# Will this change to a Trainium2 kernel pass its check?

The kernel runs 3 model parts in a row (qwen306, citri, f5) on the 8 cores of one Trainium2 chip. It is written with Tile and Bass and kept as a source tree under src/, which a build step joins into one file. The check builds it, runs it in the instruction-level simulator with the race detector on, and compares the outputs with a reference. The source before the change passes.

## The change

~~~diff
--- a/src/citri/halo.py
+++ b/src/citri/halo.py
@@ -3,6 +3,7 @@
 from src.common.order import Section
 def edges(k):
     nc, q, t = k.nc, k.q, k.t
+    k.pid = nc.vector.partition_id()
     with Section(k, "citri_edges") as s:
         s.dve(nc.vector.memset(t["eA"][:], 0.0))
         m = s.dve(nc.vector.memset(t["eS"][:], 1.0))
@@ -18,7 +19,7 @@
     nc.vector.tensor_copy(xc[:, :, 4:68], q["y0T"][:, 0:6, 0:64])
     nc.vector.tensor_copy(xc[:, :, 76:92], q["y0T"][:, 0:6, 64:80])
     for at, slot, last in ((0, 0, 1), (68, 2, 0), (72, 8, 1), (92, 10, 0)):
-        src = t["eA"][:, bass.ds(k.pid_dve + slot, 1), 24 * last : 24 * last + 24]
+        src = t["eA"][:, bass.ds(k.pid + slot, 1), 24 * last : 24 * last + 24]
         m = s.dve(nc.vector.tensor_copy(xc[:, :, at : at + 4], src.rearrange("p o (k t) -> p (o k) t", k=6)))
     s.ends_at(m, xc, q["y0T"], t["eA"])
     return m
@@ -27,7 +28,7 @@
     s.dve.need(ready)
     for c0, slot in ((0, 0), (90, 10)):
         x = t["xc1"][:, :, c0 : c0 + 2]
-        flag = t["eA"][:, bass.ds(k.pid_dve + slot, 1), 48:49].to_broadcast([128, 6, 2])
+        flag = t["eA"][:, bass.ds(k.pid + slot, 1), 48:49].to_broadcast([128, 6, 2])
         m = s.dve(nc.vector.tensor_tensor(out=x, in0=x, in1=flag, op=k.alu.mult))
     s.ends_at(m, t["eA"])
     return m
--- a/src/common/kit.py
+++ b/src/common/kit.py
@@ -12,6 +12,4 @@
         self.arena = Arena(self.nc, stack)
         self.consts = Consts(self)
         self.stream = Stream(self)
-        self.pid = self.nc.sync.partition_id()
-        self.pid_dve = self.nc.vector.partition_id()
 
--- a/src/common/softmax.py
+++ b/src/common/softmax.py
@@ -2,21 +2,19 @@
 ALU, ACT, AX = mybir.AluOpType, mybir.ActivationFunctionType, mybir.AxisListType
 class RowStats:
     def __init__(self, ap, n):
-        self.nm, self.bias, self.total, self.rinv = (ap[:, n * i : n * i + n] for i in range(4))
-def softmax_rows(k, s, st, u, scores, p, written, p_free, scale=None):
-    nc = k.nc
+        self.nm, self.total, self.rinv = (ap[:, n * i : n * i + n] for i in range(3))
+def exp_rows(k, s, st, u, scores, p, written, p_free):
     col = lambda ap: ap[:, u : u + 1]
     s.dve.need(written)
-    m = s.dve(nc.vector.tensor_reduce(out=col(st.nm), in_=scores, axis=AX.X, op=ALU.max, negate=True))
-    bias = col(st.nm)
-    if scale is not None:
-        s.dve.need(m)
-        bias = col(st.bias)
-        m = s.dve(nc.vector.tensor_tensor(out=bias, in0=col(st.nm), in1=scale, op=ALU.mult))
+    m = s.dve(k.nc.vector.tensor_reduce(out=col(st.nm), in_=scores, axis=AX.X, op=ALU.max, negate=True))
     s.act.need(m, p_free)
-    read = s.act(nc.scalar.activation(p, scores, ACT.Exp, bias=bias, scale=1.0 if scale is None else scale, accum_out=col(st.total)))
-    s.dve.need(read)
-    m = s.dve(nc.vector.reciprocal(out=col(st.rinv), in_=col(st.total)))
-    s.pool.need(m)
-    return read, s.pool(nc.gpsimd.tensor_scalar(out=p, in0=p, scalar1=col(st.rinv), scalar2=None, op0=ALU.mult))
+    return s.act(k.nc.scalar.activation(p, scores, ACT.Exp, bias=col(st.nm), accum_out=col(st.total)))
+def normalize(k, s, st, u, blocks, ready):
+    nc, n = k.nc, len(blocks)
+    s.dve.need(*ready)
+    m = s.dve(nc.vector.reciprocal(out=st.rinv[:, u : u + n], in_=st.total[:, u : u + n]))
+    s.dve.need(m)
+    for j, p in enumerate(blocks):
+        m = s.dve(nc.vector.tensor_scalar(out=p, in0=p, scalar1=st.rinv[:, u + j : u + j + 1], scalar2=None, op0=ALU.mult))
+    return m
 
--- a/src/f5/attention.py
+++ b/src/f5/attention.py
@@ -1,7 +1,7 @@
 from concourse import mybir
 from src.common.exchange import all_gather, all_to_all
 from src.common.order import Section
-from src.common.softmax import RowStats, softmax_rows
+from src.common.softmax import RowStats, exp_rows, normalize
 from src.f5.config import KT, QT, SCALE, SHIFT_A, source
 from src.f5.norm import modulated
 from src.f5.setup import derived
@@ -62,11 +62,12 @@
                     bank = ar.bank(2 * (t % 2) + h)
                     s.pe.need(qk, v, read.get(u - 4))
                     m = s.pe(nc.tensor.matmul(bank, f["qkT"][64 * h : 64 * h + 64, 0, 128 * t : 128 * t + 128], f["qkT"][64 * h : 64 * h + 64, 1, :], start=True, stop=True))
-                    read[u], norm[u] = softmax_rows(k, s, st, u, bank, f["prob"][:, t % 2, h, :], m, turned.get(t - 2))
+                    read[u] = exp_rows(k, s, st, u, bank, f["prob"][:, t % 2, h, :], m, turned.get(t - 2))
             if 1 <= t <= QT:
                 i = t - 1
                 bank = ar.bank16(4 + i % 2)
-                s.pe.need(norm[2 * i], norm[2 * i + 1], back.get(i - 2))
+                norm[i] = normalize(k, s, st, 2 * i, [f["prob"][:, i % 2, h, :] for h in range(2)], [read[2 * i], read[2 * i + 1]])
+                s.pe.need(norm[i], back.get(i - 2))
                 for kt in range(QT):
                     for h in range(2):
                         m = nc.tensor.transpose(bank[:, 256 * kt + 128 * h : 256 * kt + 128 * h + 128], f["prob"][:, i % 2, h, 128 * kt : 128 * kt + 128], c.ident[:])
@@ -86,7 +87,7 @@
                     out[i] = s.act(nc.scalar.copy(dst, acc[64 * h : 64 * h + 64, 128 * h : 128 * h + 128]))
         s.ends_at(turned[3], f["prob"], f["qkT"], c.ident)
         s.ends_at(mixed[3], f["probT"], f["V"], ar.psum[2])
-        s.ends_at(norm[7], f["stat"])
+        s.ends_at(norm[3], f["stat"])
         s.ends_at(out[3], f["mS"], ar.psum[3])
         s.ends_at(read[7], ar.psum[0], ar.psum[1])
     all_to_all(k, [(f["mA"][:], f["mS"][:])], "R p S t -> S p R t")
--- a/src/qwen306/attention.py
+++ b/src/qwen306/attention.py
@@ -1,5 +1,5 @@
 from src.common.order import Section
-from src.common.softmax import RowStats, softmax_rows
+from src.common.softmax import RowStats, exp_rows, normalize
 from src.qwen306.config import A_TILES, B_TILES, TILES
 def place_of(q, i):
     if i in A_TILES:
@@ -10,7 +10,6 @@
 def attention(k):
     nc, q, c, ar = k.nc, k.q, k.consts, k.arena
     st = q["stat"]
-    rq = st[:, 32:56].rearrange("p (i h) -> p i h", h=3)
     rows = RowStats(st[:, 64:128], 16)
     tiles = [*A_TILES, *B_TILES]
     with Section(k, "qwen_attention") as s:
@@ -29,10 +28,11 @@
                         m = nc.tensor.matmul(pair[:, c0:c1], q["qkT"][:, h, 128 * i : 128 * i + 128], q["qkT"][:, 2, c0:c1], start=True, stop=not last)
                     m = s.pe(nc.tensor.matmul(pair[:, 128 * i : n * 128], c.ident[:], c.mask[:], start=False, stop=True))
                     p = q["prob"][:, t % 2, h, 0 : n * 128]
-                    exp[u], norm[u] = softmax_rows(k, s, rows, u, pair[:, 0 : n * 128], p, m, turned.get(t - 2), rq[:, i, h : h + 1])
+                    exp[u] = exp_rows(k, s, rows, u, pair[:, 0 : n * 128], p, m, turned.get(t - 2))
             if 1 <= t <= TILES:
                 i = tiles[t - 1]
-                s.pe.need(norm[2 * t - 2], norm[2 * t - 1])
+                norm[t - 1] = normalize(k, s, rows, 2 * t - 2, [q["prob"][:, (t - 1) % 2, h, 0 : (i + 1) * 128] for h in range(2)], [exp[2 * t - 2], exp[2 * t - 1]])
+                s.pe.need(norm[t - 1])
                 for b in range(0, i + 1, 4):
                     kts = range(b, min(b + 4, i + 1))
                     bank = ar.bank16(4 + b // 4)
@@ -41,10 +41,11 @@
                         for h in range(2):
                             m = nc.tensor.transpose(bank[:, 256 * (kt - b) + 128 * h : 256 * (kt - b) + 128 * h + 128], q["prob"][:, (t - 1) % 2, h, 128 * kt : 128 * kt + 128], c.ident[:])
                     turned[t - 1] = s.pe(m)
-                    mover = s.dve if b == 0 else s.act
+                    on_dve = b == 0 and t % 2 == 0
+                    mover = s.dve if on_dve else s.act
                     mover.need(turned[t - 1], mixed.get(t - 3))
                     dst, src = q["probT"][:, (t - 1) % 2, 256 * b : 256 * (kts[-1] + 1)], bank[:, 0 : 256 * len(kts)]
-                    back[t - 1, b] = mover(nc.vector.tensor_copy(dst, src) if b == 0 else nc.scalar.copy(dst, src))
+                    back[t - 1, b] = mover(nc.vector.tensor_copy(dst, src) if on_dve else nc.scalar.copy(dst, src))
             if t >= 2:
                 i = tiles[t - 2]
                 s.pe.need(back[t - 2, 0], back.get((t - 2, 4)), out.get(t - 4))
@@ -57,7 +58,7 @@
                 out[t - 2] = s.act(nc.scalar.copy(dst, acc.rearrange("p (h s t) -> p s h t", h=2, s=ns)))
         s.ends_at(turned[7], q["prob"], q["qkT"], c.ident, c.mask)
         s.ends_at(mixed[7], q["probT"], q["V"], ar.psum[2])
-        s.ends_at(norm[15], st)
+        s.ends_at(norm[7], st)
         s.ends_at(exp[15], ar.psum[0], ar.psum[1])
         s.ends_at(out[7], q["mixS"], ar.psum[3])
 
--- a/src/qwen306/oproj.py
+++ b/src/qwen306/oproj.py
@@ -5,9 +5,10 @@
 ALU, ACT = mybir.AluOpType, mybir.ActivationFunctionType
 def own_x(k):
     nc, x, xo = k.nc, k.ins["qwen306_x"], k.q["xo"]
-    nc.sync.dma_start(out=xo[0:64, :], in_=x[bass.ds(k.pid * 64 + 384, 64), :])
+    pid = nc.sync.partition_id()
+    nc.sync.dma_start(out=xo[0:64, :], in_=x[bass.ds(pid * 64 + 384, 64), :])
     for j, tile in enumerate((7, 0, 1, 2)):
-        nc.sync.dma_start(out=xo[64 + 16 * j : 80 + 16 * j, :], in_=x[bass.ds(k.pid * 16 + 128 * tile, 16), :])
+        nc.sync.dma_start(out=xo[64 + 16 * j : 80 + 16 * j, :], in_=x[bass.ds(pid * 16 + 128 * tile, 16), :])
 def oproj(k):
     nc, q, c, ar = k.nc, k.q, k.consts, k.arena
     with Section(k, "qwen_oproj") as s:
--- a/src/qwen306/plan.py
+++ b/src/qwen306/plan.py
@@ -6,8 +6,8 @@
     "ropeA": (20480, [P, 8, 2, 128], BF16),
     "ropeB": (24576, [P, 8, 2, 128], BF16),
     "cos": (32768, [P, 8, 64], BF16),
-    "sin": (33792, [P, 8, 128], BF16),
-    "gain": (35840, [P, 4, 128], BF16),
+    "sin": (33792, [P, 8, 64], BF16),
+    "gain": (35840, [P, 256], BF16),
     "qk": (36864, [P, 2, 384], BF16),
     "t1": (38400, [P, 2, 384], BF16),
     "t2": (39936, [P, 2, 384], BF16),
--- a/src/qwen306/qkv.py
+++ b/src/qwen306/qkv.py
@@ -2,13 +2,7 @@
 from src.common.order import Section
 from src.qwen306.config import D, EPS, HEAD, KT, SCALE, TILES
 ALU, ACT = mybir.AluOpType, mybir.ActivationFunctionType
-def table(k, s, j):
-    q, i, src, kind = k.q, 4 * (j // 4), j // 2 % 2, j % 2
-    wide = lambda ap, n, c: ap.rearrange("p (i c e) -> p i c e", i=n, c=c).to_broadcast([128, 4, 2, 64])
-    out = q["ropeB" if src else "ropeA"][:, i : i + 4, kind, :].rearrange("p i (c e) -> p i c e", c=2)
-    f = q["sin"][:, i : i + 4, :].rearrange("p i (c e) -> p i c e", c=2) if src else wide(q["cos"][:, i : i + 4, :].rearrange("p i e -> p (i e)"), 4, 1)
-    return s.pool(k.nc.gpsimd.tensor_tensor(out=out, in0=wide(q["gain"][:, 2 * kind + src, :], 1, 2), in1=f, op=ALU.mult))
-def rope(k, s, i, rk, ready, free):
+def rope(k, s, i, r, ready, free):
     nc, q = k.nc, k.q
     qk, t1, t2, rop = (q[n][:, i % 2, :] for n in ("qk", "t1", "t2", "rop"))
     a, b = q["ropeA"][:, i], q["ropeB"][:, i]
@@ -22,21 +16,19 @@
     s.dve.need(m, free)
     m = s.dve(nc.vector.tensor_tensor(out=rop, in0=t1, in1=t2, op=ALU.add))
     s.dve.need(m, ready)
-    return s.dve(nc.vector.tensor_scalar(out=rop[:, 256:384], in0=rop[:, 256:384], scalar1=rk, scalar2=SCALE, op0=ALU.mult, op1=ALU.mult))
+    for h in range(3):
+        x = rop[:, 128 * h : 128 * h + 128]
+        m = s.dve(nc.vector.tensor_scalar(out=x, in0=x, scalar1=r[:, h : h + 1], scalar2=SCALE if h == 2 else None, op0=ALU.mult, **({"op1": ALU.mult} if h == 2 else {})))
+    return m
 def qkv(k):
     nc, q, c, ar = k.nc, k.q, k.consts, k.arena
     st = q["stat"]
-    ssx, ex, rx, ee = (st[:, 8 * i : 8 * i + 8] for i in range(4))
+    ssx, ex, rx, eex = (st[:, 8 * i : 8 * i + 8] for i in range(4))
     ssh = st[:, 32:56].rearrange("p (i h) -> p i h", h=3)
     with Section(k, "qwen_qkv") as s:
         item, loaded = k.stream.use(s, "wqkv")
         w = item.t[:].rearrange("p (k n) -> p k n", k=8)
         pe_t, pe_q, pe_r, ev_t, ev_q, roped, ev_r, rstd = ([None] * 8 for _ in range(8))
-        for kind in (0, 2):
-            for e in (0, 64):
-                nc.gpsimd.tensor_copy(q["gain"][:, kind + 1, 64 - e : 128 - e], q["gain"][:, kind, e : e + 64])
-        s.pool.need(s.pool(nc.gpsimd.tensor_scalar(out=q["sin"][:, :, 0:64], in0=q["sin"][:, :, 64:128], scalar1=-1.0, scalar2=None, op0=ALU.mult)))
-        tab = [table(k, s, j) for j in range(4)]
         for t in range(TILES + 2):
             if t < TILES:
                 i = t
@@ -45,19 +37,14 @@
                 for kk in range(KT):
                     m = nc.tensor.transpose(xt[:, 128 * kk : 128 * kk + 128], q[f"xin{i}"][:, 128 * kk : 128 * kk + 128], c.ident[:])
                 pe_t[i] = s.pe(m)
-                mover = s.act if i % 2 == 0 else s.dve
-                mover.need(pe_t[i], pe_q[i - 2] if i > 1 else None)
-                out = q["xT"][:, i % 2].rearrange("p k n -> p (k n)")
-                ev_t[i] = mover(nc.scalar.copy(out, xt) if i % 2 == 0 else nc.vector.tensor_copy(out, xt))
-                a = s.dve(nc.vector.scalar_tensor_tensor(out=q["junkx"][:], in0=q[f"xin{i}"][:], scalar=1.0, in1=q[f"xin{i}"][:], op0=ALU.mult, op1=ALU.mult, accum_out=ssx[:, i : i + 1]))
+                s.dve.need(pe_t[i], pe_q[i - 2] if i > 1 else None)
+                ev_t[i] = s.dve(nc.vector.tensor_copy(q["xT"][:, i % 2].rearrange("p k n -> p (k n)"), xt))
+                s.act.need(rstd[i - 1] if i else None)
+                a = s.act(nc.scalar.activation(q["junkx"][:], q[f"xin{i}"][:], ACT.Square, accum_out=ssx[:, i : i + 1]))
                 s.dve.need(a)
                 a = s.dve(nc.vector.tensor_scalar(out=ex[:, i : i + 1], in0=ssx[:, i : i + 1], scalar1=1.0 / D, scalar2=EPS, op0=ALU.mult, op1=ALU.add))
-                s.dve.need(a)
-                eps = s.dve(nc.vector.tensor_scalar(out=ee[:, i : i + 1], in0=ex[:, i : i + 1], scalar1=EPS, scalar2=None, op0=ALU.mult))
                 s.pool.need(a)
                 rstd[i] = s.pool(nc.gpsimd.tensor_tensor(out=rx[:, i : i + 1], in0=ex[:, i : i + 1], in1=c.minus_half[:], op=ALU.pow))
-                if i < 4:
-                    tab.append(table(k, s, 4 + i))
             if 1 <= t <= TILES:
                 i = t - 1
                 s.pe.need(ev_t[i], ev_q[i - 2] if i > 1 else None)
@@ -73,11 +60,13 @@
                 s.act.need(rstd[i])
                 ev_q[i] = s.act(nc.scalar.activation(q["V"][:, i, :], acc[:, 384:512], ACT.Identity, scale=rx[:, i : i + 1]))
                 s.dve.need(sums)
-                m = s.dve(nc.vector.tensor_scalar(out=ssh[:, i, :], in0=ssh[:, i, :], scalar1=1.0 / HEAD, scalar2=ee[:, i : i + 1], op0=ALU.mult, op1=ALU.add))
+                ee = s.dve(nc.vector.tensor_scalar(out=eex[:, i : i + 1], in0=ex[:, i : i + 1], scalar1=EPS, scalar2=None, op0=ALU.mult))
+                s.dve.need(ee)
+                m = s.dve(nc.vector.tensor_scalar(out=ssh[:, i, :], in0=ssh[:, i, :], scalar1=1.0 / HEAD, scalar2=eex[:, i : i + 1], op0=ALU.mult, op1=ALU.add))
                 s.pool.need(m)
                 m = s.pool(nc.gpsimd.tensor_tensor(out=ssh[:, i, :], in0=ssh[:, i, :], in1=c.minus_half[:].to_broadcast([128, 3]), op=ALU.pow))
-                s.dve.need(moved, tab[4 * (i // 4) + 3])
-                roped[i] = rope(k, s, i, ssh[:, i, 2:3], m, pe_r[i - 2] if i > 1 else None)
+                s.dve.need(moved)
+                roped[i] = rope(k, s, i, ssh[:, i, :], m, pe_r[i - 2] if i > 1 else None)
             if t >= 2:
                 i = t - 2
                 s.pe.need(roped[i], ev_r[i - 2] if i > 1 else None)
@@ -90,7 +79,6 @@
         k.stream.free(s, "wqkv", pe_q[7])
         for i in range(TILES):
             s.ends_at(roped[i], q[f"xin{i}"])
-        s.ends_at(tab[7], q["cos"], q["sin"], q["gain"])
         s.ends_at(pe_q[7], q["xT"], ar.psum[0])
         s.ends_at(roped[7], *(q[n] for n in ("qk", "ropeA", "ropeB", "t1", "t2", "junk", "junkx", "stat")), c.minus_half)
         s.ends_at(pe_r[7], q["rop"], c.ident)
--- a/src/qwen306/start.py
+++ b/src/qwen306/start.py
@@ -7,26 +7,33 @@
     load_x = lambda s, i: s.dma(k.loads[i], q[f"xin{i}"][:], x[128 * i : 128 * (i + 1), :])
     with Section(k, "qwen_start") as s:
         ident = c.build(s)
-        rows = c.load_rows(s, k.loads[8], {"g_a": ins["qwen306_g_a"], "g_m": ins["qwen306_g_m"]}, 0)
+        rows = c.load_rows(s, k.loads[8], {n: ins[f"qwen306_{n}"] for n in ("g_a", "g_qn", "g_kn", "g_m")}, 0)
         xin = [load_x(s, 0)]
         item = k.stream.pump(s, "wqkv", (nc.sync, nc.scalar, nc.scalar))
+        load = lambda sem, out, src: s.dma(k.loads[sem], out, src.rearrange("(i p) f -> p i f", p=128), nc.scalar)
+        cs, sn = load(10, q["cos"][:], ins["qwen306_cos"]), load(11, q["sin"][:], ins["qwen306_sin"])
         xin += [load_x(s, i) for i in range(1, 8)]
-        load = lambda sem, out, src: s.dma(k.loads[sem], out, src, nc.scalar)
-        cs = load(10, q["cos"][:], ins["qwen306_cos"].rearrange("(i p) f -> p i f", p=128))
-        sn = load(11, q["sin"][:, :, 64:128], ins["qwen306_sin"].rearrange("(i p) f -> p i f", p=128))
-        for j, name in enumerate(("qwen306_g_qn", "qwen306_g_kn")):
-            gain = load(9, q["gain"][:, 2 * j, :], ins[name][:].unsqueeze(0).to_broadcast([128, 128]))
         for i in range(8):
             s.ends_at(xin[i], q[f"xin{i}"])
-        s.ends_at(gain, q["gain"])
-        s.ends_at(cs, q["cos"])
-        s.ends_at(sn, q["sin"])
         cols = c.turn_rows(s, 0, 6, (ident, rows))
+        gain = k.arena.bank(7)[:, 0:256]
+        for j, n in enumerate(("g_qn", "g_kn")):
+            m = nc.tensor.matmul(gain[:, 128 * j : 128 * j + 128], *reversed(c.bias_row(n, 0, 128)), start=True, stop=True)
+        s.act.need(s.pe(m))
+        g = s.act(nc.scalar.copy(q["gain"][:], gain))
+        s.dve.need(g, cs, sn)
+        for kind in range(2):
+            wide = lambda e: q["gain"][:, 128 * kind + e : 128 * kind + e + 64].unsqueeze(1).to_broadcast([128, 8, 64])
+            for e in (0, 64):
+                nc.vector.tensor_tensor(out=q["ropeA"][:, :, kind, e : e + 64], in0=q["cos"][:], in1=wide(e), op=ALU.mult)
+            nc.vector.scalar_tensor_tensor(out=q["ropeB"][:, :, kind, 0:64], in0=q["sin"][:], scalar=-1.0, in1=wide(64), op0=ALU.mult, op1=ALU.mult)
+            m = s.dve(nc.vector.tensor_tensor(out=q["ropeB"][:, :, kind, 64:128], in0=q["sin"][:], in1=wide(0), op=ALU.mult))
+        s.ends_at(m, q["gain"], q["cos"], q["sin"], q["ropeA"], q["ropeB"])
         w = item.t[:].rearrange("p (k n) -> p k n", k=8)
         s.dve.need(item.mark, cols)
         for kk in range(8):
             scaled = s.dve(nc.vector.tensor_scalar(out=w[:, kk, :], in0=w[:, kk, :], scalar1=c.col("g_a", kk), scalar2=None, op0=ALU.mult))
-        s.ends_at(scaled, item.t)
+        s.ends_at(scaled, item.t, k.arena.psum[3])
     k.stream.fill("wo3")
 def vectors(k):
     ins, c = k.ins, k.consts
~~~

## Review

Nothing has been read yet beyond the change itself. This call is to list the files of the source tree, so that the places for Section and Consts can be found. Which files does src hold?

~~~text
$ wc -l src/*
    1 src/NAME
  206 src/build.py
   10 src/citri/config.py
   58 src/citri/gate.py
   33 src/citri/halo.py
  104 src/citri/mix.py
   49 src/citri/plan.py
   30 src/common/arena.py
   73 src/common/consts.py
    9 src/common/exchange.py
   16 src/common/kit.py
   24 src/common/norm.py
   45 src/common/order.py
   21 src/common/softmax.py
   44 src/common/stream.py
   92 src/f5/attention.py
    9 src/f5/config.py
   70 src/f5/mlp.py
   24 src/f5/norm.py
   51 src/f5/plan.py
   63 src/f5/setup.py
   54 src/main.py
   62 src/qwen306/attention.py
    9 src/qwen306/config.py
   65 src/qwen306/mlp.py
   54 src/qwen306/oproj.py
   49 src/qwen306/plan.py
   98 src/qwen306/qkv.py
   37 src/qwen306/start.py
 1460 total
~~~

The listing shows src/common/order.py at 45 lines. This call reads src/common/order.py. How does Section create waits, and what do need, ends_at and the engine wrappers do?

~~~text
$ cat -n src/common/order.py | sed -n '1,45p'
1	from typing import NamedTuple
2	class Mark(NamedTuple):
3	    lane: object
4	    n: int
5	class Lane:
6	    def __init__(self, engine, sem):
7	        self.engine, self.sem, self.n, self.seen = engine, sem, 0, {}
8	    def __call__(self, inst):
9	        inst.then_inc(self.sem, 1)
10	        self.n += 1
11	        return Mark(self, self.n)
12	    def need(self, *marks):
13	        for m in marks:
14	            if m is not None and self.seen.get(m.lane, 0) < m.n:
15	                self.engine.wait_ge(m.lane.sem, m.n)
16	                self.seen[m.lane] = m.n
17	class Section:
18	    def __init__(self, kit, name):
19	        self.kit, self.name, nc = kit, name, kit.nc
20	        self.pe = Lane(nc.tensor, kit.sems["pe"])
21	        self.act = Lane(nc.scalar, kit.sems["act"])
22	        self.dve = Lane(nc.vector, kit.sems["dve"])
23	        self.pool = Lane(nc.gpsimd, kit.sems["pool"])
24	        self.sp = Lane(nc.sync, kit.sems["sp"])
25	        self.dmas, self.ends, self.done = {}, {}, {}
26	    def __enter__(self):
27	        self.guard = self.kit.tc.tile_critical(name=self.name, done=self.done)
28	        self.guard.__enter__()
29	        return self
30	    def dma(self, sem, out, in_, engine=None):
31	        lane = self.dmas.setdefault(id(sem), Lane(None, sem))
32	        (engine or self.kit.nc.sync).dma_start(out=out, in_=in_).then_inc(sem, 16)
33	        lane.n += 16
34	        return Mark(lane, lane.n)
35	    def ends_at(self, mark, *tensors):
36	        for t in tensors:
37	            self.ends[id(t)] = (t, mark)
38	    def __exit__(self, *exc):
39	        if exc[0] is None:
40	            for t, mark in self.ends.values():
41	                self.done.setdefault((mark.lane.sem, mark.n), []).append(t[:])
42	            for lane in (self.pe, self.act, self.dve, self.pool, self.sp, *self.dmas.values()):
43	                if lane.n:
44	                    self.done.setdefault((lane.sem, lane.n), [])
45	        return self.guard.__exit__(*exc)
~~~

The listing shows src/common/consts.py at 73 lines, which the changed start section uses through load_rows, turn_rows, bias_row and col. This call reads that file. What do those four functions read and write, and with which waits?

~~~text
$ cat -n src/common/consts.py | sed -n '1,73p'
1	from concourse import mybir
2	from src.common.arena import BF16, F32, KEEP, P
3	ALU = mybir.AluOpType
4	FAR = -(2.0**100)
5	class Consts:
6	    def __init__(self, kit):
7	        self.kit, at = kit, kit.arena.at
8	        self.ident = at("ident", [P, P], BF16, KEEP)
9	        self.ones = at("ones", [P, P], BF16, KEEP + 256)
10	        self.mask = at("mask", [P, P], BF16, KEEP + 512)
11	        self.rows = [at(f"rows{i}", [P, P], BF16, KEEP + 768 + 256 * i) for i in range(3)]
12	        self.cols = [at(f"cols{i}", [P, P], F32, KEEP + 1536 + 512 * i) for i in range(3)]
13	        self.eps6 = at("eps6", [P, 1], F32, KEEP + 3072)
14	        self.minus_half = at("minus_half", [P, 1], F32, KEEP + 3104)
15	        self.ident32 = at("ident32", [P, P], F32, KEEP + 3200)
16	        self.ones32 = at("ones32", [P, P], F32, KEEP + 3712)
17	        self.cols16 = at("cols16", [P, P], BF16, KEEP + 4224)
18	        self.where, self.used = {}, [0, 0, 0]
19	    def build(self, s):
20	        nc = self.kit.nc
21	        m0 = s.dve(nc.vector.memset(self.ident[:], 0.0))
22	        m1 = s.dve(nc.vector.memset(self.mask[:], 0.0))
23	        one = s.dve(nc.vector.memset(self.ones[:], 2.0**-10))
24	        eps = s.dve(nc.vector.memset(self.eps6[:], 1e-6))
25	        half = s.dve(nc.vector.memset(self.minus_half[:], -0.5))
26	        full = s.dve(nc.vector.memset(self.ones32[:], 1.0))
27	        s.ends_at(s.dve(nc.vector.memset(self.rows[2][:], 0.0)), self.rows[2])
28	        s.pool.need(m0)
29	        ident = s.pool(nc.gpsimd.affine_select(out=self.ident[:], in_=self.ident[:], pattern=[[-1, P]], compare_op=ALU.not_equal, fill=1.0, base=0, channel_multiplier=1))
30	        s.pool.need(m1)
31	        mask = s.pool(nc.gpsimd.affine_select(out=self.mask[:], in_=self.mask[:], pattern=[[-1, P]], compare_op=ALU.is_ge, fill=FAR, base=0, channel_multiplier=1))
32	        s.dve.need(ident)
33	        wide = s.dve(nc.vector.tensor_copy(self.ident32[:], self.ident[:]))
34	        s.ends_at(wide, self.ident, self.ident32, self.ones, self.ones32, self.eps6, self.minus_half)
35	        s.ends_at(mask, self.mask)
36	        return ident
37	    def place(self, name, page, n):
38	        self.where[name] = (page, self.used[page], n)
39	        self.used[page] += n
40	        assert self.used[page] <= P, name
41	        return self.where[name]
42	    def load_rows(self, s, sem, vectors, page):
43	        mark = None
44	        for name, v in vectors.items():
45	            flat = v[:] if len(v.shape) == 1 else v[:, :].flatten()
46	            width = min(P, flat.shape[0])
47	            _, r, n = self.place(name, page, flat.shape[0] // width)
48	            mark = s.dma(sem, self.rows[page][r : r + n, 0:width], flat.rearrange("(r f) -> r f", f=width))
49	        s.ends_at(mark, self.rows[page])
50	        return mark
51	    def turn_rows(self, s, page, bank, ready):
52	        nc, n = self.kit.nc, self.used[page]
53	        s.pe.need(*ready)
54	        t = self.kit.arena.bank16(bank)[:, 0:n]
55	        done = s.pe(nc.tensor.transpose(t, self.rows[page][0:n, :], self.ident[0:n, 0:n]))
56	        s.dve.need(done)
57	        mark = s.dve(nc.vector.tensor_copy(self.cols[page][:, 0:n], t))
58	        if page == 1:
59	            s.dve.need(mark)
60	            mark = s.dve(nc.vector.tensor_copy(self.cols16[:, 0:n], self.cols[1][:, 0:n]))
61	            s.ends_at(mark, self.cols16)
62	        s.ends_at(mark, self.cols[page], self.rows[page], self.ident, self.kit.arena.psum[bank // 2])
63	        return mark
64	    def col(self, name, i=0):
65	        page, r, n = self.where[name]
66	        return self.cols[page][:, r + i : r + i + 1]
67	    def span(self, name):
68	        page, r, n = self.where[name]
69	        return self.cols[page][:, r : r + n]
70	    def bias_row(self, name, i, n):
71	        page, r, _ = self.where[name]
72	        rows = self.used[page]
73	        return self.rows[page][0:rows, :], self.ident[0:rows, r + i : r + i + 1].to_broadcast([rows, n])
~~~

Consts shows that bias_row gives all used rows of a page and a broadcast identity column. The listing shows src/main.py at 54 lines, the root of the build. This call reads that file. In which order do the sections run, and where do edges and own_x come into use?

~~~text
$ cat -n src/main.py | sed -n '1,54p'
1	from contextlib import ExitStack
2	from src.common.exchange import all_to_all
3	from src.common.kit import Kit
4	from src.citri import plan as cplan
5	from src.citri.gate import gate, turn_out
6	from src.citri.halo import edges
7	from src.citri.mix import mix
8	from src.f5 import plan as fplan
9	from src.f5.attention import attention as f5_attention, enter as f5_enter
10	from src.f5.mlp import mlp as f5_mlp, send_out as f5_send_out
11	from src.f5.setup import modulation
12	from src.qwen306 import plan as qplan
13	from src.qwen306.attention import attention
14	from src.qwen306.mlp import mlp, send_out
15	from src.qwen306.oproj import oproj, own_x
16	from src.qwen306.qkv import qkv
17	from src.qwen306.start import start, vectors
18	EIGHT = ("core_a", "core_b", "hbm")
19	def input_shard_spec():
20	    spec = {f"qwen306_w_{n}": (None, EIGHT) for n in "qkv"}
21	    spec |= {f"f5_w_{n}": (None, EIGHT) for n in ("q", "k", "v", "mod")}
22	    return spec | {f"f5_b_{n}": (EIGHT,) for n in ("q", "k", "v", "mod")}
23	def tile_stack_qwen306_citri_f5_kernel(tc, ins, outs):
24	    with ExitStack() as stack:
25	        k = Kit(tc, ins, outs, stack)
26	        k.q = k.arena.plan(qplan.TABLE, "q")
27	        k.t = k.arena.plan(cplan.TABLE, "c")
28	        k.stream.plan(qplan.loads(ins))
29	        k.stream.plan(cplan.loads(ins))
30	        k.f = k.arena.plan(fplan.TABLE, "f")
31	        k.stream.plan(fplan.loads(ins))
32	        start(k)
33	        qkv(k)
34	        own_x(k)
35	        k.stream.fill("up5")
36	        vectors(k)
37	        attention(k)
38	        all_to_all(k, [(k.q["mixA"][:, h].rearrange("p r h t -> p r (h t)"), k.q["mixS"][:, h].rearrange("p s h t -> p s (h t)")) for h in range(2)], "R p S f -> S p R f")
39	        oproj(k)
40	        k.stream.fill("down3")
41	        mlp(k)
42	        k.stream.fill("fwo0")
43	        edges(k)
44	        send_out(k)
45	        mix(k, 0)
46	        gate(k, 0)
47	        mix(k, 1)
48	        modulation(k)
49	        gate(k, 1)
50	        f5_enter(k)
51	        turn_out(k)
52	        f5_attention(k)
53	        f5_mlp(k)
54	        f5_send_out(k)
~~~

Order.py shows each Section starts its Lane counts at zero and ends_at keeps one mark per tensor, the last one given; main.py shows edges after mlp. The plan in the change places sin at offset 33792 and gain at 35840, and qk starts at 36864, so the smaller tables of the change stay inside. This call reads src/qwen306/qkv.py. Which marks order junkx, stat, xT and the rope tables?

~~~text
$ cat -n src/qwen306/qkv.py | sed -n '1,80p'
1	from concourse import mybir
2	from src.common.order import Section
3	from src.qwen306.config import D, EPS, HEAD, KT, SCALE, TILES
4	ALU, ACT = mybir.AluOpType, mybir.ActivationFunctionType
5	def table(k, s, j):
6	    q, i, src, kind = k.q, 4 * (j // 4), j // 2 % 2, j % 2
7	    wide = lambda ap, n, c: ap.rearrange("p (i c e) -> p i c e", i=n, c=c).to_broadcast([128, 4, 2, 64])
8	    out = q["ropeB" if src else "ropeA"][:, i : i + 4, kind, :].rearrange("p i (c e) -> p i c e", c=2)
9	    f = q["sin"][:, i : i + 4, :].rearrange("p i (c e) -> p i c e", c=2) if src else wide(q["cos"][:, i : i + 4, :].rearrange("p i e -> p (i e)"), 4, 1)
10	    return s.pool(k.nc.gpsimd.tensor_tensor(out=out, in0=wide(q["gain"][:, 2 * kind + src, :], 1, 2), in1=f, op=ALU.mult))
11	def rope(k, s, i, rk, ready, free):
12	    nc, q = k.nc, k.q
13	    qk, t1, t2, rop = (q[n][:, i % 2, :] for n in ("qk", "t1", "t2", "rop"))
14	    a, b = q["ropeA"][:, i], q["ropeB"][:, i]
15	    heads = lambda ap, c0, c1: ap.rearrange("p (h e) -> p h e", e=128)[:, :, c0:c1]
16	    for h0, h1, kind in ((0, 2, 0), (2, 3, 1)):
17	        cut = lambda ap, c0, c1: heads(ap, c0, c1)[:, h0:h1, :]
18	        wide = lambda ap, c0, c1: ap[:, kind : kind + 1, c0:c1].to_broadcast([128, h1 - h0, c1 - c0])
19	        nc.vector.tensor_tensor(out=cut(t1, 0, 128), in0=cut(qk, 0, 128), in1=wide(a, 0, 128), op=ALU.mult)
20	        nc.vector.tensor_tensor(out=cut(t2, 0, 64), in0=cut(qk, 64, 128), in1=wide(b, 0, 64), op=ALU.mult)
21	        m = s.dve(nc.vector.tensor_tensor(out=cut(t2, 64, 128), in0=cut(qk, 0, 64), in1=wide(b, 64, 128), op=ALU.mult))
22	    s.dve.need(m, free)
23	    m = s.dve(nc.vector.tensor_tensor(out=rop, in0=t1, in1=t2, op=ALU.add))
24	    s.dve.need(m, ready)
25	    return s.dve(nc.vector.tensor_scalar(out=rop[:, 256:384], in0=rop[:, 256:384], scalar1=rk, scalar2=SCALE, op0=ALU.mult, op1=ALU.mult))
26	def qkv(k):
27	    nc, q, c, ar = k.nc, k.q, k.consts, k.arena
28	    st = q["stat"]
29	    ssx, ex, rx, ee = (st[:, 8 * i : 8 * i + 8] for i in range(4))
30	    ssh = st[:, 32:56].rearrange("p (i h) -> p i h", h=3)
31	    with Section(k, "qwen_qkv") as s:
32	        item, loaded = k.stream.use(s, "wqkv")
33	        w = item.t[:].rearrange("p (k n) -> p k n", k=8)
34	        pe_t, pe_q, pe_r, ev_t, ev_q, roped, ev_r, rstd = ([None] * 8 for _ in range(8))
35	        for kind in (0, 2):
36	            for e in (0, 64):
37	                nc.gpsimd.tensor_copy(q["gain"][:, kind + 1, 64 - e : 128 - e], q["gain"][:, kind, e : e + 64])
38	        s.pool.need(s.pool(nc.gpsimd.tensor_scalar(out=q["sin"][:, :, 0:64], in0=q["sin"][:, :, 64:128], scalar1=-1.0, scalar2=None, op0=ALU.mult)))
39	        tab = [table(k, s, j) for j in range(4)]
40	        for t in range(TILES + 2):
41	            if t < TILES:
42	                i = t
43	                s.pe.need(ev_t[i - 2] if i > 1 else None)
44	                xt = ar.bank16(i % 2)
45	                for kk in range(KT):
46	                    m = nc.tensor.transpose(xt[:, 128 * kk : 128 * kk + 128], q[f"xin{i}"][:, 128 * kk : 128 * kk + 128], c.ident[:])
47	                pe_t[i] = s.pe(m)
48	                mover = s.act if i % 2 == 0 else s.dve
49	                mover.need(pe_t[i], pe_q[i - 2] if i > 1 else None)
50	                out = q["xT"][:, i % 2].rearrange("p k n -> p (k n)")
51	                ev_t[i] = mover(nc.scalar.copy(out, xt) if i % 2 == 0 else nc.vector.tensor_copy(out, xt))
52	                a = s.dve(nc.vector.scalar_tensor_tensor(out=q["junkx"][:], in0=q[f"xin{i}"][:], scalar=1.0, in1=q[f"xin{i}"][:], op0=ALU.mult, op1=ALU.mult, accum_out=ssx[:, i : i + 1]))
53	                s.dve.need(a)
54	                a = s.dve(nc.vector.tensor_scalar(out=ex[:, i : i + 1], in0=ssx[:, i : i + 1], scalar1=1.0 / D, scalar2=EPS, op0=ALU.mult, op1=ALU.add))
55	                s.dve.need(a)
56	                eps = s.dve(nc.vector.tensor_scalar(out=ee[:, i : i + 1], in0=ex[:, i : i + 1], scalar1=EPS, scalar2=None, op0=ALU.mult))
57	                s.pool.need(a)
58	                rstd[i] = s.pool(nc.gpsimd.tensor_tensor(out=rx[:, i : i + 1], in0=ex[:, i : i + 1], in1=c.minus_half[:], op=ALU.pow))
59	                if i < 4:
60	                    tab.append(table(k, s, 4 + i))
61	            if 1 <= t <= TILES:
62	                i = t - 1
63	                s.pe.need(ev_t[i], ev_q[i - 2] if i > 1 else None)
64	                acc = ar.bank(2 + i % 2)
65	                for kk in range(KT):
66	                    m = nc.tensor.matmul(acc, q["xT"][:, i % 2, kk, :], w[:, kk, :], start=kk == 0, stop=kk == KT - 1)
67	                pe_q[i] = s.pe(m)
68	                s.act.need(pe_q[i], *([roped[i - 2], ev_q[i - 2]] if i > 1 else []))
69	                qk = q["qk"][:, i % 2, :]
70	                moved = s.act(nc.scalar.copy(qk, acc[:, 0:384]))
71	                for h in range(3):
72	                    sums = s.act(nc.scalar.activation(q["junk"][:, i % 2, 128 * h : 128 * h + 128], acc[:, 128 * h : 128 * h + 128], ACT.Square, accum_out=ssh[:, i, h : h + 1]))
73	                s.act.need(rstd[i])
74	                ev_q[i] = s.act(nc.scalar.activation(q["V"][:, i, :], acc[:, 384:512], ACT.Identity, scale=rx[:, i : i + 1]))
75	                s.dve.need(sums)
76	                m = s.dve(nc.vector.tensor_scalar(out=ssh[:, i, :], in0=ssh[:, i, :], scalar1=1.0 / HEAD, scalar2=ee[:, i : i + 1], op0=ALU.mult, op1=ALU.add))
77	                s.pool.need(m)
78	                m = s.pool(nc.gpsimd.tensor_tensor(out=ssh[:, i, :], in0=ssh[:, i, :], in1=c.minus_half[:].to_broadcast([128, 3]), op=ALU.pow))
79	                s.dve.need(moved, tab[4 * (i // 4) + 3])
80	                roped[i] = rope(k, s, i, ssh[:, i, 2:3], m, pe_r[i - 2] if i > 1 else None)
~~~

Main.py shows attention after qkv, own_x and vectors. This call reads src/qwen306/attention.py before the change. Which waits order prob, probT, the score banks and the transposed banks across the three stages?

~~~text
$ cat -n src/qwen306/attention.py | sed -n '1,62p'
1	from src.common.order import Section
2	from src.common.softmax import RowStats, softmax_rows
3	from src.qwen306.config import A_TILES, B_TILES, TILES
4	def place_of(q, i):
5	    if i in A_TILES:
6	        j = 2 * (i - 3)
7	        return q["mixS"][:, 0, j : j + 2, :, :], 2
8	    j = 16 * B_TILES.index(i)
9	    return q["mixS"][:, 1, :, :, j : j + 16], 8
10	def attention(k):
11	    nc, q, c, ar = k.nc, k.q, k.consts, k.arena
12	    st = q["stat"]
13	    rq = st[:, 32:56].rearrange("p (i h) -> p i h", h=3)
14	    rows = RowStats(st[:, 64:128], 16)
15	    tiles = [*A_TILES, *B_TILES]
16	    with Section(k, "qwen_attention") as s:
17	        exp, norm, turned, back, mixed, out = {}, {}, {}, {}, {}, {}
18	        for t in range(TILES + 2):
19	            if t < TILES:
20	                i = tiles[t]
21	                n = i + 1
22	                for h in range(2):
23	                    u = 2 * t + h
24	                    pair = ar.psum[h]
25	                    s.pe.need(exp.get(u - 2))
26	                    for c0 in range(0, n * 128, 512):
27	                        c1 = min(c0 + 512, n * 128)
28	                        last = c1 == n * 128
29	                        m = nc.tensor.matmul(pair[:, c0:c1], q["qkT"][:, h, 128 * i : 128 * i + 128], q["qkT"][:, 2, c0:c1], start=True, stop=not last)
30	                    m = s.pe(nc.tensor.matmul(pair[:, 128 * i : n * 128], c.ident[:], c.mask[:], start=False, stop=True))
31	                    p = q["prob"][:, t % 2, h, 0 : n * 128]
32	                    exp[u], norm[u] = softmax_rows(k, s, rows, u, pair[:, 0 : n * 128], p, m, turned.get(t - 2), rq[:, i, h : h + 1])
33	            if 1 <= t <= TILES:
34	                i = tiles[t - 1]
35	                s.pe.need(norm[2 * t - 2], norm[2 * t - 1])
36	                for b in range(0, i + 1, 4):
37	                    kts = range(b, min(b + 4, i + 1))
38	                    bank = ar.bank16(4 + b // 4)
39	                    s.pe.need(back.get((t - 2, b)), back.get((t - 3, b)))
40	                    for kt in kts:
41	                        for h in range(2):
42	                            m = nc.tensor.transpose(bank[:, 256 * (kt - b) + 128 * h : 256 * (kt - b) + 128 * h + 128], q["prob"][:, (t - 1) % 2, h, 128 * kt : 128 * kt + 128], c.ident[:])
43	                    turned[t - 1] = s.pe(m)
44	                    mover = s.dve if b == 0 else s.act
45	                    mover.need(turned[t - 1], mixed.get(t - 3))
46	                    dst, src = q["probT"][:, (t - 1) % 2, 256 * b : 256 * (kts[-1] + 1)], bank[:, 0 : 256 * len(kts)]
47	                    back[t - 1, b] = mover(nc.vector.tensor_copy(dst, src) if b == 0 else nc.scalar.copy(dst, src))
48	            if t >= 2:
49	                i = tiles[t - 2]
50	                s.pe.need(back[t - 2, 0], back.get((t - 2, 4)), out.get(t - 4))
51	                acc = ar.bank(6 + t % 2)[:, 0:256]
52	                for kt in range(i + 1):
53	                    m = nc.tensor.matmul(acc, q["V"][:, kt, :], q["probT"][:, t % 2, 256 * kt : 256 * kt + 256], start=kt == 0, stop=kt == i)
54	                mixed[t - 2] = s.pe(m)
55	                s.act.need(mixed[t - 2])
56	                dst, ns = place_of(q, i)
57	                out[t - 2] = s.act(nc.scalar.copy(dst, acc.rearrange("p (h s t) -> p s h t", h=2, s=ns)))
58	        s.ends_at(turned[7], q["prob"], q["qkT"], c.ident, c.mask)
59	        s.ends_at(mixed[7], q["probT"], q["V"], ar.psum[2])
60	        s.ends_at(norm[15], st)
61	        s.ends_at(exp[15], ar.psum[0], ar.psum[1])
62	        s.ends_at(out[7], q["mixS"], ar.psum[3])
~~~

The listing shows src/f5/attention.py at 92 lines, and the change moves its normalization to the vector engine. This call reads it from line 13. Which waits order prob, probT and the banks, and how are the statistics cut?

~~~text
$ cat -n src/f5/attention.py | sed -n '13,92p'
13	        s.dve.need(d)
14	        h = modulated(k, s, k.t["y1T"][:, :, 0:64], 6, None, f["hS"], 0, SHIFT_A, 2)
15	        for i in range(KT):
16	            m = s.dve(nc.vector.tensor_scalar(out=f["xb"][:, i, :], in0=k.t["y1T"][:, source(i), 0:64], scalar1=f["mb"][:, i : i + 1], scalar2=None, op0=ALU.add))
17	        s.ends_at(h, f["hS"])
18	        s.ends_at(m, f["xb"], k.t["y1T"], f["mb"])
19	    all_gather(k, f["hA"][:].rearrange("p r k t -> p r (k t)"), f["hS"][:].rearrange("p k t -> p (k t)"), "R p f -> S p R f")
20	def qkv(k, s):
21	    nc, f, c, ar = k.nc, k.f, k.consts, k.arena
22	    item, loaded = k.stream.use(s, "fqkv")
23	    w = item.t[:].rearrange("p (k n) -> p k n", k=KT)
24	    s.pe.need(loaded)
25	    biased = []
26	    for j, (bias, scale) in enumerate(((c.span("f5_b_q"), 1.0), (f["bk8"][:], SCALE), (c.span("f5_b_v"), 1.0))):
27	        for kk in range(KT):
28	            m = nc.tensor.matmul(ar.bank(j), w[:, kk, 128 * j : 128 * j + 128], f["hA"][:, :, kk, :], start=kk == 0, stop=kk == KT - 1)
29	        last = s.pe(m)
30	        s.act.need(last)
31	        biased.append(s.act(nc.scalar.activation(f["qb"][:, j, :], ar.bank(j), ACT.Identity, bias=bias, scale=scale)))
32	    out = []
33	    for j in range(2):
34	        s.pe.need(biased[j])
35	        m = s.pe(nc.tensor.matmul(ar.bank(3 + j), f["turn"][:], f["qb"][:, j, :], start=True, stop=True))
36	        s.dve.need(biased[j])
37	        a = s.dve(nc.vector.tensor_tensor(out=f["t1"][:, j, :], in0=f["qb"][:, j, :], in1=f["cosT"][:], op=ALU.mult))
38	        s.dve.need(m)
39	        b = s.dve(nc.vector.tensor_tensor(out=f["t2"][:, j, :], in0=ar.bank(3 + j), in1=f["sinT"][:], op=ALU.mult))
40	        s.dve.need(a, b)
41	        out.append(s.dve(nc.vector.tensor_tensor(out=f["qkT"][:, j, :], in0=f["t1"][:, j, :], in1=f["t2"][:, j, :], op=ALU.add)))
42	    s.pe.need(biased[2])
43	    for i in range(QT):
44	        m = nc.tensor.transpose(ar.bank16(5)[:, 128 * i : 128 * i + 128], f["qb"][:, 2, 128 * i : 128 * i + 128], c.ident[:])
45	    s.act.need(s.pe(m))
46	    v = s.act(nc.scalar.copy(f["V"][:].rearrange("p i n -> p (i n)"), ar.bank16(5)[:, 0:512]))
47	    k.stream.free(s, "fqkv", last)
48	    s.ends_at(last, f["hA"])
49	    s.ends_at(v, f["qb"])
50	    s.ends_at(out[1], f["t1"], f["t2"], f["turn"], f["cosT"], f["sinT"], f["bk8"], c.cols[2])
51	    return out[1], v
52	def attention(k):
53	    nc, f, c, ar = k.nc, k.f, k.consts, k.arena
54	    st = RowStats(f["stat"][:], 8)
55	    with Section(k, "f5_attention") as s:
56	        qk, v = qkv(k, s)
57	        read, norm, turned, back, mixed, out = {}, {}, {}, {}, {}, {}
58	        for t in range(QT + 2):
59	            if t < QT:
60	                for h in range(2):
61	                    u = 2 * t + h
62	                    bank = ar.bank(2 * (t % 2) + h)
63	                    s.pe.need(qk, v, read.get(u - 4))
64	                    m = s.pe(nc.tensor.matmul(bank, f["qkT"][64 * h : 64 * h + 64, 0, 128 * t : 128 * t + 128], f["qkT"][64 * h : 64 * h + 64, 1, :], start=True, stop=True))
65	                    read[u], norm[u] = softmax_rows(k, s, st, u, bank, f["prob"][:, t % 2, h, :], m, turned.get(t - 2))
66	            if 1 <= t <= QT:
67	                i = t - 1
68	                bank = ar.bank16(4 + i % 2)
69	                s.pe.need(norm[2 * i], norm[2 * i + 1], back.get(i - 2))
70	                for kt in range(QT):
71	                    for h in range(2):
72	                        m = nc.tensor.transpose(bank[:, 256 * kt + 128 * h : 256 * kt + 128 * h + 128], f["prob"][:, i % 2, h, 128 * kt : 128 * kt + 128], c.ident[:])
73	                turned[i] = s.pe(m)
74	                s.dve.need(turned[i], mixed.get(i - 2))
75	                back[i] = s.dve(nc.vector.tensor_copy(f["probT"][:, i % 2, :], bank))
76	            if t >= 2:
77	                i = t - 2
78	                acc = ar.bank(6 + i % 2)[:, 0:256]
79	                s.pe.need(back[i], out.get(i - 2))
80	                for kt in range(QT):
81	                    m = nc.tensor.matmul(acc, f["V"][:, kt, :], f["probT"][:, i % 2, 256 * kt : 256 * kt + 256], start=kt == 0, stop=kt == QT - 1)
82	                mixed[i] = s.pe(m)
83	                s.act.need(mixed[i])
84	                for h in range(2):
85	                    dst = f["mS"][64 * h : 64 * h + 64, 2 * i : 2 * i + 2, :].rearrange("p s t -> p (s t)")
86	                    out[i] = s.act(nc.scalar.copy(dst, acc[64 * h : 64 * h + 64, 128 * h : 128 * h + 128]))
87	        s.ends_at(turned[3], f["prob"], f["qkT"], c.ident)
88	        s.ends_at(mixed[3], f["probT"], f["V"], ar.psum[2])
89	        s.ends_at(norm[7], f["stat"])
90	        s.ends_at(out[3], f["mS"], ar.psum[3])
91	        s.ends_at(read[7], ar.psum[0], ar.psum[1])
92	    all_to_all(k, [(f["mA"][:], f["mS"][:])], "R p S t -> S p R t")
~~~

The change removes k.pid and k.pid_dve from the kit and makes new values in edges and own_x. This call greps the whole of src for both names and for partition_id. Which lines read either value?

~~~text
$ grep -rnE 'pid|partition_id' src
src/citri/halo.py:21:        src = t["eA"][:, bass.ds(k.pid_dve + slot, 1), 24 * last : 24 * last + 24]
src/citri/halo.py:30:        flag = t["eA"][:, bass.ds(k.pid_dve + slot, 1), 48:49].to_broadcast([128, 6, 2])
src/qwen306/oproj.py:8:    nc.sync.dma_start(out=xo[0:64, :], in_=x[bass.ds(k.pid * 64 + 384, 64), :])
src/qwen306/oproj.py:10:        nc.sync.dma_start(out=xo[64 + 16 * j : 80 + 16 * j, :], in_=x[bass.ds(k.pid * 16 + 128 * tile, 16), :])
src/common/kit.py:15:        self.pid = self.nc.sync.partition_id()
src/common/kit.py:16:        self.pid_dve = self.nc.vector.partition_id()
~~~

The grep over src shows pid_dve read in halo.py lines 21 and 30, pid read in oproj.py lines 8 and 10, and both set in kit.py. This call reads src/citri/halo.py. Which functions read the partition value, and on which engine?

~~~text
$ cat -n src/citri/halo.py | sed -n '1,33p'
1	from concourse import bass
2	from src.common.exchange import all_gather
3	from src.common.order import Section
4	def edges(k):
5	    nc, q, t = k.nc, k.q, k.t
6	    with Section(k, "citri_edges") as s:
7	        s.dve(nc.vector.memset(t["eA"][:], 0.0))
8	        m = s.dve(nc.vector.memset(t["eS"][:], 1.0))
9	        s.dve.need(m)
10	        for ab, (lo, hi) in enumerate(((0, 64), (64, 80))):
11	            ends = q["y0T"][:, 0:6, lo:hi].rearrange("p k (f t) -> p k f t", t=4)[:, :, :: (hi - lo) // 4 - 1, :]
12	            m = s.dve(nc.vector.tensor_copy(t["eS"][:, ab, 0:48].rearrange("p (f k t) -> p k f t", f=2, k=6), ends))
13	        s.ends_at(m, t["eA"], t["eS"], q["y0T"])
14	    all_gather(k, t["eA"][:, 1:17, :].rearrange("p (a r) x -> p a r x", a=2), t["eS"][:], "R p a x -> S p a R x")
15	def own_columns(k, s):
16	    nc, q, t = k.nc, k.q, k.t
17	    xc = t["xc0"]
18	    nc.vector.tensor_copy(xc[:, :, 4:68], q["y0T"][:, 0:6, 0:64])
19	    nc.vector.tensor_copy(xc[:, :, 76:92], q["y0T"][:, 0:6, 64:80])
20	    for at, slot, last in ((0, 0, 1), (68, 2, 0), (72, 8, 1), (92, 10, 0)):
21	        src = t["eA"][:, bass.ds(k.pid_dve + slot, 1), 24 * last : 24 * last + 24]
22	        m = s.dve(nc.vector.tensor_copy(xc[:, :, at : at + 4], src.rearrange("p o (k t) -> p (o k) t", k=6)))
23	    s.ends_at(m, xc, q["y0T"], t["eA"])
24	    return m
25	def blank_outside(k, s, ready):
26	    nc, t = k.nc, k.t
27	    s.dve.need(ready)
28	    for c0, slot in ((0, 0), (90, 10)):
29	        x = t["xc1"][:, :, c0 : c0 + 2]
30	        flag = t["eA"][:, bass.ds(k.pid_dve + slot, 1), 48:49].to_broadcast([128, 6, 2])
31	        m = s.dve(nc.vector.tensor_tensor(out=x, in0=x, in1=flag, op=k.alu.mult))
32	    s.ends_at(m, t["eA"])
33	    return m
~~~

Qkv.py was read to line 80 of 98. This call reads its last lines and no more. Which marks end ropeA, ropeB, stat, the item and the banks at the close of the qkv section?

~~~text
$ cat -n src/qwen306/qkv.py | sed -n '80,98p'
80	                roped[i] = rope(k, s, i, ssh[:, i, 2:3], m, pe_r[i - 2] if i > 1 else None)
81	            if t >= 2:
82	                i = t - 2
83	                s.pe.need(roped[i], ev_r[i - 2] if i > 1 else None)
84	                rt = ar.bank16(4 + i % 2)[:, 0:384]
85	                for h in range(3):
86	                    m = nc.tensor.transpose(rt[:, 128 * h : 128 * h + 128], q["rop"][:, i % 2, 128 * h : 128 * h + 128], c.ident[:])
87	                pe_r[i] = s.pe(m)
88	                s.dve.need(pe_r[i])
89	                ev_r[i] = s.dve(nc.vector.tensor_copy(q["qkT"][:, :, 128 * i : 128 * i + 128], rt.rearrange("p (h n) -> p h n", h=3)))
90	        k.stream.free(s, "wqkv", pe_q[7])
91	        for i in range(TILES):
92	            s.ends_at(roped[i], q[f"xin{i}"])
93	        s.ends_at(tab[7], q["cos"], q["sin"], q["gain"])
94	        s.ends_at(pe_q[7], q["xT"], ar.psum[0])
95	        s.ends_at(roped[7], *(q[n] for n in ("qk", "ropeA", "ropeB", "t1", "t2", "junk", "junkx", "stat")), c.minus_half)
96	        s.ends_at(pe_r[7], q["rop"], c.ident)
97	        s.ends_at(ev_r[7], q["qkT"], ar.psum[2])
98	        s.ends_at(ev_q[7], q["V"], ar.psum[1])
~~~

Qkv.py lines 91 to 98 end stat at roped[7] and psum[1] at ev_q[7], and halo.py reads the partition value on the vector engine. This call greps src for bias_row, rows pages, RowStats, softmax_rows, the rope tables, own_columns and blank_outside. Which other readers or writers are there?

~~~text
$ grep -rnE 'bias_row|\.rows\[|RowStats|softmax_rows|"(gain|sin|cos|ropeA|ropeB)"|turn_rows|own_columns|blank_outside|"stat"' src
src/citri/mix.py:6:from src.citri.halo import own_columns
src/citri/mix.py:22:            s.pe.need(own_columns(k, s))
src/citri/mix.py:63:                lhs, rhs = c.bias_row(f"b_up{b}", 4 * g + i, n)
src/citri/mix.py:99:        s.ends_at(m_up, t["h"], c.rows[2], c.ident)
src/citri/gate.py:5:from src.citri.halo import blank_outside
src/citri/gate.py:39:                conv_in = blank_outside(k, s, x1)
src/citri/halo.py:15:def own_columns(k, s):
src/citri/halo.py:25:def blank_outside(k, s, ready):
src/qwen306/start.py:15:        cs = load(10, q["cos"][:], ins["qwen306_cos"].rearrange("(i p) f -> p i f", p=128))
src/qwen306/start.py:16:        sn = load(11, q["sin"][:, :, 64:128], ins["qwen306_sin"].rearrange("(i p) f -> p i f", p=128))
src/qwen306/start.py:18:            gain = load(9, q["gain"][:, 2 * j, :], ins[name][:].unsqueeze(0).to_broadcast([128, 128]))
src/qwen306/start.py:21:        s.ends_at(gain, q["gain"])
src/qwen306/start.py:22:        s.ends_at(cs, q["cos"])
src/qwen306/start.py:23:        s.ends_at(sn, q["sin"])
src/qwen306/start.py:24:        cols = c.turn_rows(s, 0, 6, (ident, rows))
src/qwen306/plan.py:6:    "ropeA": (20480, [P, 8, 2, 128], BF16),
src/qwen306/plan.py:7:    "ropeB": (24576, [P, 8, 2, 128], BF16),
src/qwen306/plan.py:8:    "cos": (32768, [P, 8, 64], BF16),
src/qwen306/plan.py:9:    "sin": (33792, [P, 8, 128], BF16),
src/qwen306/plan.py:10:    "gain": (35840, [P, 4, 128], BF16),
src/qwen306/plan.py:17:    "stat": (45056, [P, 128], F32),
src/qwen306/attention.py:2:from src.common.softmax import RowStats, softmax_rows
src/qwen306/attention.py:12:    st = q["stat"]
src/qwen306/attention.py:14:    rows = RowStats(st[:, 64:128], 16)
src/qwen306/attention.py:32:                    exp[u], norm[u] = softmax_rows(k, s, rows, u, pair[:, 0 : n * 128], p, m, turned.get(t - 2), rq[:, i, h : h + 1])
src/qwen306/qkv.py:8:    out = q["ropeB" if src else "ropeA"][:, i : i + 4, kind, :].rearrange("p i (c e) -> p i c e", c=2)
src/qwen306/qkv.py:9:    f = q["sin"][:, i : i + 4, :].rearrange("p i (c e) -> p i c e", c=2) if src else wide(q["cos"][:, i : i + 4, :].rearrange("p i e -> p (i e)"), 4, 1)
src/qwen306/qkv.py:10:    return s.pool(k.nc.gpsimd.tensor_tensor(out=out, in0=wide(q["gain"][:, 2 * kind + src, :], 1, 2), in1=f, op=ALU.mult))
src/qwen306/qkv.py:14:    a, b = q["ropeA"][:, i], q["ropeB"][:, i]
src/qwen306/qkv.py:28:    st = q["stat"]
src/qwen306/qkv.py:37:                nc.gpsimd.tensor_copy(q["gain"][:, kind + 1, 64 - e : 128 - e], q["gain"][:, kind, e : e + 64])
src/qwen306/qkv.py:38:        s.pool.need(s.pool(nc.gpsimd.tensor_scalar(out=q["sin"][:, :, 0:64], in0=q["sin"][:, :, 64:128], scalar1=-1.0, scalar2=None, op0=ALU.mult)))
src/qwen306/qkv.py:93:        s.ends_at(tab[7], q["cos"], q["sin"], q["gain"])
src/qwen306/qkv.py:95:        s.ends_at(roped[7], *(q[n] for n in ("qk", "ropeA", "ropeB", "t1", "t2", "junk", "junkx", "stat")), c.minus_half)
src/qwen306/oproj.py:15:            c.turn_rows(s, page, 5 + page - 1, ())
src/common/consts.py:27:        s.ends_at(s.dve(nc.vector.memset(self.rows[2][:], 0.0)), self.rows[2])
src/common/consts.py:48:            mark = s.dma(sem, self.rows[page][r : r + n, 0:width], flat.rearrange("(r f) -> r f", f=width))
src/common/consts.py:49:        s.ends_at(mark, self.rows[page])
src/common/consts.py:51:    def turn_rows(self, s, page, bank, ready):
src/common/consts.py:55:        done = s.pe(nc.tensor.transpose(t, self.rows[page][0:n, :], self.ident[0:n, 0:n]))
(52 lines in all)
~~~

Mix.py line 63 takes bias_row as left and right operand, the reverse of the new start. This call greps src for matmuls that name lhs, rhs, a broadcast or ones, and for the stat, prob and probT shapes. Which existing lines give a broadcast to the matrix engine?

~~~text
$ grep -rnE 'matmul\(.*(lhs|rhs|broadcast|ones)|"(stat|prob|probT)":' src
src/citri/mix.py:64:                m = nc.tensor.matmul(acc, lhs, rhs, start=False, stop=True)
src/qwen306/plan.py:17:    "stat": (45056, [P, 128], F32),
src/qwen306/plan.py:20:    "prob": (0, [P, 2, 2, 1024], BF16),
src/qwen306/plan.py:21:    "probT": (8192, [P, 2, 2048], BF16),
src/common/norm.py:6:        m = k.nc.tensor.matmul(acc, (ones or k.consts.ones)[:], t, start=i == 0, stop=i == len(tiles) - 1)
src/common/norm.py:13:        m = nc.tensor.matmul(var, t, c.ones[:, 0:1], start=i == 0, stop=i == len(squares) - 1)
src/common/norm.py:21:    s.dve.need(s.pe(nc.tensor.matmul(wide, c.ones32[0:n, :], diag[0:n, 0:n], start=True, stop=True)))
src/f5/mlp.py:40:                m = nc.tensor.matmul(tile(bank, i), lhs, rhs, start=False, stop=True)
src/f5/plan.py:29:    "prob": (40960, [P, 2, 2, 512], BF16),
src/f5/plan.py:30:    "probT": (45056, [P, 2, 1024], BF16),
src/f5/plan.py:31:    "stat": (49152, [P, 32], F32),
~~~

The last grep shows f5 stat with 32 columns and bias_row matmuls with the broadcast on the right in mix.py line 64; no line read gives a matmul a broadcast as weights. Open points are that operand and the late partition_id. Does the changed kernel pass the check?

## Verdict

1. The change builds rope tables in start, squares on ACT, normalizes all heads in rope, moves softmax normalization to DVE, and makes partition values late.
2. Memory: sin ends at 33792+1024=34816, gain at 35840+512=36352, below qk at 36864.
3. Start: the gain copy waits for PE, the tables wait for g, cs and sn; m ends them. psum[3] ends at scaled, behind both banks' readers. PE reads rows[0] and ident after their listed mark, but consts.py shows no later writer. Table signs and halves equal the old Pool code.
4. qkv: junkx rewrites wait for rstd[i-1], behind the previous square. The eex read of ex[i] has a later DVE wait between (ee[i-1], or for tile 0 the next square's chain). roped[i] follows the square, so xin and junkx end truly.
5. Attention: DVE waits for both exps, reciprocal is waited for, PE waits for norm, the next exp for turned[t-2]. Bank 4 and 5 and probT reuse follow back and mixed marks, whichever engine copies. Waits name only earlier marks, so no cycle. f5 is alike; 3*8 columns fit 32.
6. pid: four readers, all after their new definition, same engines.
7. Heaviest risk, still open: a zero-stride weight operand and mid-kernel partition_id; likely harmless. Extra bf16 rounding of q is likely within tolerance.

Forecast: passes.

## The check

~~~text
tile_stack_qwen306_citri_f5.py: 27 modules, 1277 lines
Relative error of output 0 in the simulator: 2.983e-03
Relative error of output 1 in the simulator: 3.465e-03
Relative error of output 2 in the simulator: 4.288e-03
1 passed
~~~

## What the pass rests on

The check answered the question before it: the changed kernel passed, with relative errors of 2.983e-03, 3.465e-03 and 4.288e-03. The matrix engine's wait for the vector engine's in-place normalization in the qwen306 attention is new in form. Does taking away that one wait make the race detector report prob?

In src/qwen306/attention.py the line s.pe.need(norm[t - 1]) guards the prob rows: normalize rewrites them in place on the vector engine, and the matrix engine then transposes them. Without it, the transposes of tile t-1 stay ordered behind its exponents for t below TILES, through the score matmul's wait for exp[u - 2], but nothing orders them with the multiplication by rinv. The read and the write of the same prob bytes are then unordered, so the race detector should name them in the qwen306 attention.

~~~diff
--- a/src/qwen306/attention.py
+++ b/src/qwen306/attention.py
@@ -32,7 +32,6 @@
             if 1 <= t <= TILES:
                 i = tiles[t - 1]
                 norm[t - 1] = normalize(k, s, rows, 2 * t - 2, [q["prob"][:, (t - 1) % 2, h, 0 : (i + 1) * 128] for h in range(2)], [exp[2 * t - 2], exp[2 * t - 1]])
-                s.pe.need(norm[t - 1])
                 for b in range(0, i + 1, 4):
                     kts = range(b, min(b + 4, i + 1))
                     bank = ar.bank16(4 + b // 4)
~~~

data race: the build succeeds, and the race detector raises a RaceCondition on q_prob between the vector engine's tensor_scalar write in normalize and the matrix engine's transpose read.

~~~text
tile_stack_qwen306_citri_f5.py: 27 modules, 1276 lines
E   concourse.bass_interp.WorkerRaceCondition: Worker process crashed during simulation: 1 (exit code 1), 2 (exit code 1), 3 (exit code 1), 4 (exit code 1), 5 (exit code 1), 6 (exit code 1), 7 (exit code 1), 8 (exit code 1)
E   Worker 1 raised bass_rust.RaceCondition: Single-core race (core 0)
E   WRITE(timed_kernel/q_prob_147) without proper synchronization with prior op READ(timed_kernel/q_prob_147) which is PE instruction #166, but this WRITE is only synchronized with PE instructions through #165.
E   Prior Instruction I-901 :  PE Matmult out=[dt.bfloat16@pair2_set:[[2048, 128], [1, 128]]] in=[dt.bfloat16@timed_kernel/ident_110_set:[[128, 128], [1, 128]], dt.bfloat16@timed_kernel/q_prob_147_set:[[4096, 128], [1, 128]]] start_tensor_calc=True stop_tensor_calc=True is_transpose=True tile_size=(128, 128) tile_position=(0, 0)  layer=timed_kernel
E   Current Instruction I-899 : DVE TensorScalarPtr wait:S[load0]>=16 out=[dt.bfloat16@timed_kernel/q_prob_147_set:[[4096, 128], [1, 512]]] in=[dt.bfloat16@timed_kernel/q_prob_147_set:[[4096, 128], [1, 512]], dt.float32@timed_kernel/q_stat_144_set+96:[[128, 128], [1, 1]]] op0=AluOpType.mult reverse0=False op1=AluOpType.bypass reverse1=False apply_transpose=False is_tensor_scalar_addr=False is_scalar_tensor_tensor=False is_tensor_tensor_scan=False negate_second_output=False  update:S[lane_dve]++1 layer=timed_kernel
E   Prior READ AP: PhysicalAccessPattern(ap=[[4096, 128], [1, 128]], offset=0, dtype=dt.bfloat16, dynamic_ap_info=None, memref='timed_kernel/q_prob_147', memsetref='timed_kernel/q_prob_147_set', shape_register=None, bass_ap=None)
E   Current WRITE AP: PhysicalAccessPattern(ap=[[4096, 128], [1, 512]], offset=0, dtype=dt.bfloat16, dynamic_ap_info=None, memref='timed_kernel/q_prob_147', memsetref='timed_kernel/q_prob_147_set', shape_register=None, bass_ap=None)
E   Shadow view of prior READ:37
E   Shadow view of current WRITE:387
E   Prior Instruction Traceback:
E     File "test_sim_stack_qwen306_citri_f5.py", line 1161, in test_tile_stack_qwen306_citri_f5
E       _rtest()
E     File "test_sim_stack_qwen306_citri_f5.py", line 867, in test_tile_stack_qwen306_citri_f5
E       _ret = tile_stack_qwen306_citri_f5_kernel(tc, ins, outs)
E     File "src/main.py:37, in tile_stack_qwen306_citri_f5_kernel
E       qwen306_attention__attention(k)
E     File "src/qwen306/attention.py:41, in qwen306_attention__attention
E       m = nc.tensor.transpose(bank[:, 256 * (kt - b) + 128 * h : 256 * (kt - b) + 128 * h + 128], q["prob"][:, (t - 1) % 2, h, 128 * kt : 128 * kt + 128], c.ident[:])
E   Current Instruction Traceback:
E     File "test_sim_stack_qwen306_citri_f5.py", line 1161, in test_tile_stack_qwen306_citri_f5
E       _rtest()
E     File "test_sim_stack_qwen306_citri_f5.py", line 867, in test_tile_stack_qwen306_citri_f5
E       _ret = tile_stack_qwen306_citri_f5_kernel(tc, ins, outs)
E     File "src/main.py:37, in tile_stack_qwen306_citri_f5_kernel
E       qwen306_attention__attention(k)
E     File "src/qwen306/attention.py:34, in qwen306_attention__attention
E       norm[t - 1] = common_softmax__normalize(k, s, rows, 2 * t - 2, [q["prob"][:, (t - 1) % 2, h, 0 : (i + 1) * 128] for h in range(2)], [exp[2 * t - 2], exp[2 * t - 1]])
E     File "src/common/softmax.py:18, in common_softmax__normalize
E       m = s.dve(nc.vector.tensor_scalar(out=p, in0=p, scalar1=st.rinv[:, u + j : u + j + 1], scalar2=None, op0=common_softmax__ALU.mult))
E   caused by RuntimeError: in instruction I-899: OpDebugInfo(OpDebugInfoData { op_name: None, tensorizer_id: None, filename: Some("tile_stack_qwen306_citri_f5.py"), lineno: Some(477), bass_funcname: Some("common_softmax__normalize"), kernel_name: Some("test_tile_stack_qwen306_citri_f5:timed_kernel"), 
E   (The other workers' errors are in this exception's `raised`, and on stderr.)
1 failed
~~~

## Why

In the changed src/qwen306/attention.py, `normalize` (src/common/softmax.py) multiplies `prob` in place on the vector engine, and `s.pe.need(norm[t - 1])` makes the matrix engine wait on `lane_dve` before transposing those rows. The changed kernel passed. With that line removed, the build went through and worker 1 raised RaceCondition on `q_prob`: the DVE TensorScalarPtr write was not synchronized with a prior PE transpose read. The runs isolate this wait in the qwen306 attention; they do not isolate the f5 attention, the rope tables built in start, the `junkx` ordering in qkv, or the later `partition_id` values.

In these runs the qwen306 attention held where the transposes of `prob` waited for its in-place normalization on the vector engine, and failed where that wait was missing.

Read before the verdict: src/common/order.py:1-45, src/common/consts.py:1-73, src/main.py:1-54, src/qwen306/qkv.py:1-80, src/qwen306/attention.py:1-62, src/f5/attention.py:13-92, src/citri/halo.py:1-33, src/qwen306/qkv.py:80-98.
